# Will this change to a Trainium2 kernel pass its check?

The kernel runs 3 model parts in a row (ast, sdxl, stablelm) on the 8 cores of one Trainium2 chip. It is written with Tile and Bass and kept as a source tree under src/, which a build step joins into one file. The check builds it, runs it in the instruction-level simulator with the race detector on, and compares the outputs with a reference. The source before the change passes.

## The change

~~~diff
--- a/src/ast/attention.py
+++ b/src/ast/attention.py
@@ -17,7 +17,7 @@
     bias, banks = p.wide_of("b_o", i), k.arena.banks[4:6]
     seeds = [seed(k, bank, bias[:, at : at + n], (0, p.x[:, at : at + n])) for (_, _, at, n), bank in zip(PIECES, banks)]
     k.stream.ahead = 4
-    k.stream.window((19, 22)[i], (k.pe, k.pe.at))
+    k.stream.window((13, 15)[i], (k.pe, k.pe.at))
     filler()
     project(k, p, f"ast{i}_o", p.mix_in, PIECES, banks, seeds, HEADS.phases(p.got), meanwhile)
 
--- a/src/ast/layer.py
+++ b/src/ast/layer.py
@@ -18,7 +18,6 @@
         warm(5)
         p.early.turn(k.arena.banks[0])
     def first_steps():
-        p.ones = ones_row(k, p.K, slice(0, HEADS.units), cleared)
         p.x_mark = k.dve, k.dve.tick(nc.vector.tensor_copy(p.x[:, :WIDTH], p.x_in[:]))
     def clear_rest():
         rest = slice(HEADS.units, 5)
@@ -27,7 +26,9 @@
     for i in range(LAYERS):
         x = p.x_in if i == 0 else p.x
         if i == 0:
+            p.zeros = 0
             qkv(k, p, i, x, in_norm, dict(pair_a=first_steps, die_a=lambda: p.cols.turn(k.arena.banks[7])))
+            p.ones = ones_row(k, p.K, slice(0, HEADS.units), cleared)
         else:
             qkv(k, p, i, x, warm, dict(pair_a=lambda: memory.turn(k, sdxl)))
             tally, mark = k.exchange.left("die_b")
--- a/src/ast/mlp.py
+++ b/src/ast/mlp.py
@@ -21,7 +21,7 @@
         windows={},
     )
     share(k, p, norm, p.x, filler)
-    k.stream.window((21, 29)[i], (k.dve, k.dve.at), (k.act, k.act.at))
+    k.stream.window((27, 29)[i], (k.dve, k.dve.at), (k.act, k.act.at))
     if after_share:
         after_share()
     hidden(k, p, c, between)
--- a/src/common/attend.py
+++ b/src/common/attend.py
@@ -22,7 +22,7 @@
             k.stream.window(windows[2], (k.pe, k.pe.at + 8))
         if last:
             p.got["past"] = ex.past()
-    ready = [(k.pool, p.ones), *p.k_marks]
+    ready = [(k.pool, p.zeros), *p.k_marks]
     for eng in (nc.scalar, nc.vector):
         for name in heads.arrivals():
             ex.sent(name).wait(eng, ex.sent(name).at)
@@ -30,7 +30,7 @@
     att.run(ready, p, after_unit, v_bias)
     for name in heads.arrivals():
         p.got[name] = ex.got(name)
-    p.ones = zero_row(k, p.Q)
+    p.zeros = zero_row(k, p.Q)
     if gelu:
         nc.scalar.preload_act_table(ACTF.Gelu_apprx_tanh)
 class Attention:
@@ -71,6 +71,7 @@
             else:
                 rest.step(name)
         scores(2)
+        self.k.pool.wait(self.k.nc.tensor, p.ones)
         self.block(0, 0, 0)
         self.row(0, 1)
         self.block(0, 0, 1)
--- a/src/schedule.py
+++ b/src/schedule.py
@@ -48,7 +48,7 @@
             q.load_angles(k, nc.sync)
         stages = [lambda: s.cols.turn(k.arena.banks[6]), *lm_plan.constants(k, q, *k.arena.banks[6:8])]
         ast.run(k, a, warm, constants, more_loads, stages, s)
-        sdxl.attention(k, s, a.y0, a.x_mark, a.ones, lambda: ast.gather(k, a, y0_all))
+        sdxl.attention(k, s, a.y0, a.x_mark, a.zeros, lambda: ast.gather(k, a, y0_all))
         sdxl.rest(k, s, a.y0, lambda: lm.clear(k, q), lm.in_mlp(k, q), lambda: lm.early_biases(k, q))
         lm.norm(k, q)
         sdxl.gather(k, s, y1_all)
--- a/src/sdxl/layer.py
+++ b/src/sdxl/layer.py
@@ -5,8 +5,8 @@
 from src.sdxl.cross_attention import cross
 from src.sdxl.mlp import mlp
 from src.sdxl.self_attention import out, qkv
-def attention(k, p, y0, x_mark, ones, gather):
-    p.x_mark, p.ones = x_mark, ones
+def attention(k, p, y0, x_mark, zeros, gather):
+    p.x_mark, p.zeros, p.ones = x_mark, zeros, 0
     qkv(k, p, y0)
     attend(k, p, HEADS, windows=(13, 26, 13), after_v=gather, gelu=False)
 def rest(k, p, y0, after_share, steps, meanwhile):
~~~

## Review

The diff splits p.ones into p.ones and p.zeros, and attend.py now waits for p.ones on the tensor engine only after scores(2). This look reads the attend file around those hunks: what does run do before the new wait?

~~~text
$ cat -n src/common/attend.py | sed -n '1,80p'
1	from src.common.dims import ACTF, ALU, AXIS, BF16, DIE, HEAD, P, SCALE, UNIT
2	from src.common.consts import zero_row
3	from src.common.heads import mix_plan
4	from src.common.tally import Slot
5	def attend(k, p, heads, windows, after_v=None, gelu=True, v_bias=None):
6	    ex, nc = k.exchange, k.nc
7	    att = Attention(k, heads, p)
8	    k.stream.ahead = 4
9	    k.stream.window(windows[0], *p.k_marks)
10	    def v_sent():
11	        k.stream.ahead = 6
12	        k.stream.window(windows[1], *p.v_marks)
13	        if after_v:
14	            after_v()
15	    def after_unit(u):
16	        ex.drain("k0", "k", "v")
17	        for tally in (k.act, k.dve):
18	            tally.wait(nc.gpsimd, tally.at)
19	        last = u == heads.units - 1
20	        ex.send(heads.arrival(u), mix_plan(heads, u, p.mixT, p.mix_in), distances=range(DIE))
21	        if u == 0:
22	            k.stream.window(windows[2], (k.pe, k.pe.at + 8))
23	        if last:
24	            p.got["past"] = ex.past()
25	    ready = [(k.pool, p.ones), *p.k_marks]
26	    for eng in (nc.scalar, nc.vector):
27	        for name in heads.arrivals():
28	            ex.sent(name).wait(eng, ex.sent(name).at)
29	    p.rest.on_sent = v_sent
30	    att.run(ready, p, after_unit, v_bias)
31	    for name in heads.arrivals():
32	        p.got[name] = ex.got(name)
33	    p.ones = zero_row(k, p.Q)
34	    if gelu:
35	        nc.scalar.preload_act_table(ACTF.Gelu_apprx_tanh)
36	class Attention:
37	    def __init__(self, k, heads, p):
38	        self.k, self.h = k, heads
39	        self.Q, self.K, self.V, self.mixT, self.PT, self.mixn = p.Q, p.K, p.V, p.mixT, p.PT, p.mixn
40	        b = k.arena.banks
41	        self.s_banks, self.t_banks, self.a_bank, self.r_bank = b[0:4], b[4:6], b[6], b[7]
42	        self.turn_bank = Slot(self.r_bank.ap[:HEAD])
43	        self.turn_bank.credits = list(self.r_bank.credits)
44	        self.nm2, self.nmb, self.recs = p.maxima
45	        self.maxima, self.rows, self.row_read, self.t_marks, self.norm_marks = {}, {}, {}, {}, {}
46	        self.scored = self.exps = 0
47	    def run(self, ready, p, after_unit, v_bias):
48	        self.p, self.far_k, self.after_unit, self.v_bias = p, (p.got["k0"], p.got["k"]), after_unit, v_bias
49	        self.q_marks, rest = p.q_marks, p.rest
50	        last = self.last = self.h.units - 1
51	        steps = [(u, tb, half) for u in range(1, last + 1) for tb in range(3) for half in range(2)]
52	        later = list(rest.s.later)
53	        def meanwhile():
54	            if later:
55	                for name in later.pop(0):
56	                    rest.step(name)
57	        def scores(n=1):
58	            for step in steps[:n]:
59	                self.score(*step)
60	            del steps[:n]
61	        for name in rest.s.start:
62	            if name in ("own", "far"):
63	                for tally, mark in ready:
64	                    tally.wait(self.k.nc.tensor, mark)
65	                for tb in range(3):
66	                    self.half(tb, int(name == "far"))
67	            elif name == "row":
68	                self.row(0, 0)
69	            elif name == "warm":
70	                self.k.warm(2, self.r_bank)
71	            else:
72	                rest.step(name)
73	        scores(2)
74	        self.block(0, 0, 0)
75	        self.row(0, 1)
76	        self.block(0, 0, 1)
77	        meanwhile()
78	        scores(2)
79	        self.block(0, 1, 0)
80	        self.row(0, 2)
~~~

The lines show scores(2) at line 73 and the start loop with half run on the ready marks, so these precede the moved wait; self.score and self.half lie further down. Which K and Q rows does half use before line 74?

~~~text
$ cat -n src/common/attend.py | sed -n '80,159p'
80	        self.row(0, 2)
81	        self.block(0, 1, 1)
82	        meanwhile()
83	        scores(2)
84	        self.block(0, 2, 0)
85	        meanwhile()
86	        self.block(0, 2, 1)
87	        scores(2)
88	        self.row(1)
89	        scores(2)
90	        for u in range(1, last):
91	            first = u == 1
92	            self.chunk(u, 0)
93	            scores()
94	            self.before_last(u - 1)
95	            self.chunk(u, 1)
96	            if not first:
97	                self.finish(u - 1)
98	            scores()
99	            self.chunk(u, 2)
100	            if first:
101	                self.block_values(0, 0, self.a_bank)
102	            scores()
103	            self.chunk(u, 3)
104	            if first:
105	                self.block_values(0, 1, self.a_bank)
106	            scores()
107	            self.chunk(u, 4)
108	            if first:
109	                self.finish(0)
110	            scores()
111	            if not first:
112	                self.values(u, 0)
113	                self.values(u, 1)
114	            self.row(u + 1)
115	            self.chunk(u, 5)
116	            if first:
117	                self.values(u, 0)
118	                self.values(u, 1)
119	            self.values(u, 2)
120	            self.turn(u - 1)
121	            self.values(u, 3)
122	            scores()
123	        keep_up = lambda: self.k.warm(1, self.s_banks[3], 2 * P)
124	        self.block(last, 0, 0)
125	        self.before_last(last - 1)
126	        self.block(last, 0, 1)
127	        self.finish(last - 1)
128	        self.block(last, 1, 0)
129	        keep_up()
130	        self.block_values(last, 0, self.s_banks[0])
131	        self.block(last, 1, 1)
132	        keep_up()
133	        self.turn(last - 1)
134	        self.block(last, 2, 0)
135	        keep_up()
136	        self.block_values(last, 1, self.s_banks[1])
137	        self.block(last, 2, 1)
138	        keep_up()
139	        self.block_values(last, 2, self.s_banks[2])
140	        p.almost = self.k.pe, self.k.pe.at
141	        self.k.warm(2, self.t_banks[0], 2 * P)
142	        self.block_turn((0, 1), self.turn_bank, False)
143	        self.block_turn((2,), self.s_banks[3], True)
144	        self.r_bank.credits += self.turn_bank.credits
145	    def query(self, u, tb):
146	        tally, mark = self.q_marks[u]
147	        tally.wait(self.k.nc.tensor, mark)
148	        return self.Q[:, u * UNIT + tb * P : u * UNIT + (tb + 1) * P]
149	    def half(self, tb, half):
150	        k, nc = self.k, self.k.nc
151	        bank = k.arena.banks[self.p.rest.s.half_banks[tb]]
152	        if half == 1:
153	            self.far_k[0][0].wait(nc.tensor, self.far_k[0][1])
154	        q = self.query(0, tb)
155	        bank.claim(nc.tensor)
156	        k.pe.wait(nc.vector, k.pe.tick(nc.tensor.matmul(bank.ap[:, :UNIT], lhsT=q, rhs=self.K[:, half, 0, :], start=True, stop=True)))
157	        k.dve.tick(nc.vector.tensor_reduce(self.nm2[:, 0, tb, half : half + 1], bank.ap[:, :UNIT], axis=AXIS.X, op=ALU.max, negate=True))
158	        bank.give(k.dve)
159	        if half == 1:
~~~

The diff renames marks to p.ones and p.zeros and uses ones_row and zero_row from the hunks of src/ast/layer.py and src/common/attend.py. This look asks where in src/ these names are set and read, including places that the diff leaves unchanged.

~~~text
$ grep -rnE '\.ones|zeros|ones_row|zero_row|x_mark|cleared' src
src/sdxl/self_attention.py:26:    tally, mark = p.x_mark
src/sdxl/layer.py:8:def attention(k, p, y0, x_mark, ones, gather):
src/sdxl/layer.py:9:    p.x_mark, p.ones = x_mark, ones
src/sdxl/layer.py:20:    tally, mark = p.x_mark
src/sdxl/memory.py:14:    p.ones_mark = k.pool.tick(nc.gpsimd.memset(p.Vc[:, :, HEAD:], 1.0))
src/sdxl/memory.py:75:    k.pool.wait(k.nc.vector, p.ones_mark)
src/schedule.py:51:        sdxl.attention(k, s, a.y0, a.x_mark, a.ones, lambda: ast.gather(k, a, y0_all))
src/common/core.py:18:        self.ones = self.arena.kept("ones", [1, OWN], BF16)
src/common/core.py:23:        self.dve.tick(self.nc.vector.memset(self.ones[:], 1.0))
src/common/mlp.py:36:    tally, mark = p.x_mark
src/common/consts.py:61:def ones_row(k, K, units, cleared):
src/common/consts.py:62:    k.dve.wait(k.nc.gpsimd, cleared)
src/common/consts.py:65:def zero_row(k, Q):
src/common/attend.py:2:from src.common.consts import zero_row
src/common/attend.py:25:    ready = [(k.pool, p.ones), *p.k_marks]
src/common/attend.py:33:    p.ones = zero_row(k, p.Q)
src/common/residual.py:7:    m = k.pe.tick(nc.tensor.matmul(bank.ap[:OWN, : bias.shape[-1]], lhsT=k.ones[:], rhs=bias, start=True, stop=True))
src/common/residual.py:55:    p.x_mark = k.act, k.act.tick(nc.scalar.copy(x[:, at : at + cols], bank.ap[:OWN, :cols]))
src/common/residual.py:57:    k.norm.placed.append((at, *p.x_mark))
src/common/residual.py:60:            measure(k, x[:, a:z], *p.x_mark)
src/ast/layer.py:5:from src.common.consts import clear_qk, ones_row
src/ast/layer.py:12:    cleared = k.dve.at
src/ast/layer.py:21:        p.ones = ones_row(k, p.K, slice(0, HEADS.units), cleared)
src/ast/layer.py:22:        p.x_mark = k.dve, k.dve.tick(nc.vector.tensor_copy(p.x[:, :WIDTH], p.x_in[:]))
src/ast/layer.py:26:        ones_row(k, p.K, rest, k.dve.at)
src/ast/layer.py:51:    tally, mark = p.x_mark
src/ast/attention.py:15:    tally, mark = p.x_mark
src/stablelm/plan.py:14:    t = np.zeros((P, 2 * P), np.float32)
~~~

Lines 149 to 157 show half multiplying Q by K[:, half, 0, :] over all partitions; the first grep shows ones_row at src/common/consts.py line 61 and zero_row at line 65. Which row do they write on which engine, what clears Q and K before, and can an unset ones row alter the product of half?

~~~text
$ cat -n src/common/consts.py | sed -n '35,75p'
35	                n = src.shape[-1] // P
36	                self.k.side(self.name, self.rows[at : at + n, :], src.rearrange("(n p) -> n p", p=P), queue)
37	    def turn(self, bank):
38	        k, nc = self.k, self.k.nc
39	        k.loaded(self.name, nc.tensor)
40	        k.pool.wait(nc.tensor, k.ident_mark)
41	        bank.claim(nc.tensor)
42	        out = bank.ap.bitcast(BF16)[:, : self.total]
43	        m = k.pe.tick(nc.tensor.transpose(out, self.rows[: self.total, :], k.ident[: self.total, : self.total]))
44	        k.pe.wait(nc.vector, m)
45	        m = k.dve.tick(nc.vector.tensor_copy(self.cols[:], out))
46	        bank.give(k.dve)
47	        for eng in (nc.vector, nc.scalar):
48	            k.dve.wait(eng, m)
49	    def by_layer(self, key, layer, n):
50	        at = self.first[key] + 2 * n + layer
51	        return self.cols[:, at : at + 1]
52	    def get(self, key, start=0, n=1):
53	        key, layer = key if key not in self.first else (key, 0)
54	        at = self.first[key] + layer * self.layer_cols[key] + start
55	        return self.cols[:, at : at + n]
56	def clear_qk(k, Q, K, V, units):
57	    nc = k.nc
58	    k.dve.tick(nc.vector.memset(V[:, 0, :, units, HEAD:], 1.0))
59	    k.dve.tick(nc.vector.memset(Q[64:P, units.start * UNIT : units.stop * UNIT], 0.0))
60	    k.dve.tick(nc.vector.memset(K[64:P, :, units], 0.0))
61	def ones_row(k, K, units, cleared):
62	    k.dve.wait(k.nc.gpsimd, cleared)
63	    k.pool.wait(k.nc.gpsimd, k.pool.at)
64	    return k.pool.tick(k.nc.gpsimd.memset(K[64:65, :, units], 1.0))
65	def zero_row(k, Q):
66	    nc = k.nc
67	    k.pe.wait(nc.gpsimd, k.pe.at)
68	    k.pool.wait(nc.gpsimd, k.pool.at)
69	    return k.pool.tick(nc.gpsimd.memset(Q[64:65], 0.0))
~~~

The grep of src/ shows ones_row and x_mark in src/ast/layer.py, where the diff moves the ones_row call from the pair_a hook to after qkv. What do clear_qk, cleared and clear_rest do there, in which order do they run, and which k.dve.at do cleared and clear_rest take?

~~~text
$ cat -n src/ast/layer.py | sed -n '1,60p'
1	from src.ast.attention import out, qkv
2	from src.ast.config import HEADS, LAYERS, OWN_BLOCKS, WIDTH
3	from src.ast.mlp import mlp
4	from src.common.attend import attend
5	from src.common.consts import clear_qk, ones_row
6	from src.common.dims import HEAD, OWN
7	from src.common.norm import measure
8	from src.sdxl import memory
9	def run(k, p, warm, constants, more_loads, stages, sdxl):
10	    nc = k.nc
11	    clear_qk(k, p.Q, p.K, p.V, slice(0, HEADS.units))
12	    cleared = k.dve.at
13	    loaded = k.loaded("x", nc.vector)
14	    for a in (0, 384):
15	        measure(k, p.x_in[:, a : a + 384], *loaded)
16	    k.warm(8, k.arena.banks[5])
17	    def in_norm():
18	        warm(5)
19	        p.early.turn(k.arena.banks[0])
20	    def first_steps():
21	        p.ones = ones_row(k, p.K, slice(0, HEADS.units), cleared)
22	        p.x_mark = k.dve, k.dve.tick(nc.vector.tensor_copy(p.x[:, :WIDTH], p.x_in[:]))
23	    def clear_rest():
24	        rest = slice(HEADS.units, 5)
25	        clear_qk(k, p.Q, p.K, p.V, rest)
26	        ones_row(k, p.K, rest, k.dve.at)
27	    for i in range(LAYERS):
28	        x = p.x_in if i == 0 else p.x
29	        if i == 0:
30	            qkv(k, p, i, x, in_norm, dict(pair_a=first_steps, die_a=lambda: p.cols.turn(k.arena.banks[7])))
31	        else:
32	            qkv(k, p, i, x, warm, dict(pair_a=lambda: memory.turn(k, sdxl)))
33	            tally, mark = k.exchange.left("die_b")
34	            tally.wait(nc.sync, mark)
35	            more_loads()
36	        v_bias = lambda u, i=i: p.cols.by_layer("b_v", i, u)[:HEAD]
37	        attend(k, p, HEADS, windows=(0, 22, 0), v_bias=v_bias)
38	        if i == 0:
39	            constants()
40	        if i == 0:
41	            out(k, p, i, lambda: k.warm(4, k.arena.banks[3]), lambda: k.warm(2, k.arena.banks[3]))
42	        else:
43	            out(k, p, i, lambda: memory.make(k, sdxl, stages[:3]))
44	        if i == 1:
45	            sdxl.load_wide(k, ("b_o",))
46	        if i == 0:
47	            mlp(k, p, i, False, warm, clear_rest)
48	        else:
49	            mlp(k, p, i, True, warm, between={OWN_BLOCKS - 1: lambda: [stage() for stage in stages[3:]]})
50	def gather(k, p, y0_all):
51	    tally, mark = p.x_mark
52	    tally.wait(k.nc.gpsimd, mark)
53	    k.exchange.send("y0", lambda me, to: [(p.y0[:, :], y0_all[me * OWN : (me + 1) * OWN, :])] if to == 0 else [])
54	    k.exchange.got("y0")
~~~

Line 157 of src/common/attend.py stores the negated maxima after the product of half. What do the remaining part of half, and row, score, block and the chunks read of Q and K, and where does the ones row of K enter?

~~~text
$ cat -n src/common/attend.py | sed -n '159,238p'
159	        if half == 1:
160	            k.dve.wait(nc.vector, k.dve.at)
161	            nm = self.nm2[:, 0, tb]
162	            self.maxima[0, tb] = k.dve.tick(nc.vector.tensor_tensor(self.nmb[:, 0, tb : tb + 1], nm[:, 0:1], nm[:, 1:2], op=ALU.min))
163	    def score(self, u, tb, half):
164	        k, nc = self.k, self.k.nc
165	        self.scored += half == 0
166	        first = 2 * ((self.scored + 1) % 2)
167	        pair, q = self.s_banks[first : first + 2], self.query(u, tb)
168	        pair[half].claim(nc.tensor)
169	        if half == 1:
170	            self.far_k[1][0].wait(nc.tensor, self.far_k[1][1])
171	        ins = nc.tensor.matmul(pair[half].ap[:, :UNIT], lhsT=q, rhs=self.K[:, half, u, :], start=True, stop=True)
172	        if half == 0:
173	            return
174	        k.pe.wait(nc.vector, k.pe.tick(ins))
175	        if u >= 2:
176	            k.pe.wait(nc.vector, self.row_read[u - 2])
177	        src = k.arena.psum[:, first : first + 2, :UNIT]
178	        self.maxima[u, tb] = k.dve.tick(nc.vector.tensor_reduce(self.nmb[:, u % 2, tb : tb + 1], src, axis=AXIS.XY, op=ALU.max, negate=True))
179	        for bank in pair:
180	            bank.give(k.dve)
181	    def row(self, u, block=None):
182	        k, nc = self.k, self.k.nc
183	        blocks = range(3) if block is None else (block,)
184	        k.dve.wait(nc.tensor, self.maxima[u, blocks[-1]])
185	        self.r_bank.claim(nc.tensor)
186	        out = self.r_bank.ap[HEAD : HEAD + 1]
187	        for tb in blocks:
188	            ins = nc.tensor.matmul(out[:, tb * P : (tb + 1) * P], lhsT=self.nmb[:, u % 2, tb : tb + 1], rhs=k.ident[:], start=True, stop=True)
189	        self.row_read[u] = k.pe.tick(ins)
190	        k.pe.wait(nc.scalar, k.pe.at)
191	        a, z = blocks[0] * P, (blocks[-1] + 1) * P
192	        m = k.act.tick(nc.scalar.copy(self.Q[HEAD : HEAD + 1, u * UNIT + a : u * UNIT + z], out[:, a:z]))
193	        for tb in blocks:
194	            self.rows[u, tb] = m
195	        self.r_bank.give(k.act)
196	    def keys(self, u, c):
197	        half, c = divmod(c, 3)
198	        return self.K[:, half, u, c * P : (c + 1) * P]
199	    def exp_bank(self):
200	        self.exps += 1
201	        bank = self.t_banks[self.exps % 2]
202	        bank.claim(self.k.nc.tensor)
203	        return bank
204	    def exp(self, step, ins, bank, src, dst):
205	        k, nc, u = self.k, self.k.nc, step[0]
206	        k.pe.wait(nc.scalar, k.pe.tick(ins))
207	        self.PT[u % 2].claim(nc.scalar)
208	        self.t_marks[step] = k.act.tick(nc.scalar.activation(dst, src, ACTF.Exp, scale=SCALE))
209	        bank.give(k.act)
210	    def chunk(self, u, c):
211	        k, nc = self.k, self.k.nc
212	        k.act.wait(nc.tensor, self.rows[u, 2])
213	        bank = self.exp_bank()
214	        ins = nc.tensor.matmul(bank.ap[:, :UNIT], lhsT=self.keys(u, c), rhs=self.Q[:, u * UNIT : (u + 1) * UNIT], start=True, stop=True)
215	        self.exp((u, c), ins, bank, bank.ap[:, :UNIT], self.PT[u % 2].ap[:, c, :])
216	    def block(self, u, tb, half):
217	        k, nc = self.k, self.k.nc
218	        k.act.wait(nc.tensor, self.rows[u, tb])
219	        bank, q = self.exp_bank(), self.query(u, tb)
220	        for c in range(3):
221	            ins = nc.tensor.matmul(bank.ap[:, c * P : (c + 1) * P], lhsT=self.keys(u, 3 * half + c), rhs=q, start=True, stop=True)
222	        src = bank.ap[:, :UNIT].rearrange("p (c n) -> p c n", c=3)
223	        self.exp((u, tb, half), ins, bank, src, self.PT[u % 2].ap[:, 3 * half : 3 * half + 3, tb * P : (tb + 1) * P])
224	    def wait_values(self, far):
225	        for tally, mark in self.p.v_marks:
226	            tally.wait(self.k.nc.tensor, mark)
227	        if far:
228	            tally, mark = self.p.got["v"]
229	            tally.wait(self.k.nc.tensor, mark)
230	    def sum(self, u, tb, c, out, start, stop):
231	        lhsT, v = self.PT[u % 2].ap[:, c, tb * P : (tb + 1) * P], self.V[:, c // 3, c % 3, u, : HEAD + 1]
232	        return self.k.nc.tensor.matmul(out, lhsT=lhsT, rhs=v, start=start, stop=stop, skip_group_check=True)
233	    def values(self, u, c):
234	        k, n = self.k, HEAD + 1
235	        if c == 0:
236	            self.a_bank.claim(k.nc.tensor)
237	        k.act.wait(k.nc.tensor, self.t_marks[u, c])
238	        for tb in range(3):
~~~

ones_row writes K[64:65, :, units] on gpsimd for every listed unit, while half (line 156) and score (line 171) read all partitions of K ahead of the moved wait. Row 64 of Q is 0 then, so values look unharmed; a race stays possible. Where does src/ name HEADS, K, k_marks and q_marks?

~~~text
$ grep -rnE 'Heads\(|HEADS =|start|half_banks|"K"|k_marks|q_marks|\.K\b' src
src/sdxl/config.py:11:HEADS = Heads(5)
src/sdxl/mlp.py:58:                ins = nc.tensor.matmul(bank.ap[:, :cols], lhsT=lhsT, rhs=w[:, m % 5, at : at + cols], start=m == 0, stop=m == OWN_BLOCKS - 1)
src/sdxl/plan.py:37:        self.Q, self.K, self.V, self.PT, self.mixn, self.mix_in = ast.Q, ast.K, ast.V, ast.PT, ast.mixn, ast.mix_in
src/sdxl/memory.py:47:        ins = k.nc.tensor.matmul(out, lhsT=p.memT[:, c, :], rhs=w[:, c, :], start=c == 0, stop=c == MEM_CHUNKS - 1)
src/sdxl/cross_attention.py:23:                ins = nc.tensor.matmul(out, lhsT=lhsT, rhs=k.norm.hT[:, c, :], start=(n, j) == (0, 0), stop=n == CHUNKS - 1, skip_group_check=True)
src/sdxl/cross_attention.py:45:        ins = nc.tensor.matmul(bank.ap[:OWN, j * MEM : (j + 1) * MEM], lhsT=p.q2[:, pair, side, :], rhs=p.KTc[:, pair, :], start=True, stop=True)
src/sdxl/cross_attention.py:75:            nc.tensor.matmul(out, lhsT=p.KTc[:, pair, :], rhs=p.q2[:, pair].rearrange("p s n -> p (s n)"), start=True, stop=False)
src/sdxl/cross_attention.py:76:            ins = nc.tensor.matmul(out, lhsT=p.onehot[:, pair - first, :], rhs=p.nmcT[:, g, :], start=False, stop=True)
src/sdxl/cross_attention.py:91:            h = heads.start + 4 * half + j
src/sdxl/cross_attention.py:92:            ins = nc.tensor.matmul(bank.ap[:OWN, j * V_COLS : (j + 1) * V_COLS], lhsT=p.PTc[:, h, :], rhs=p.Vc[:, h, :V_COLS], start=True, stop=True)
src/sdxl/cross_attention.py:146:    start = lambda n: seed(k, banks[n], bias[:, cols[n]], (0, p.x[:, cols[n]]))
src/sdxl/cross_attention.py:147:    seeds = [start(0)]
src/sdxl/cross_attention.py:150:    seeds += [start(1), start(2)]
src/sdxl/cross_attention.py:153:    seeds.append(start(3))
src/schedule.py:36:        k.start_warm()
src/schedule.py:38:        k.norm.start(k)
src/schedule.py:72:            (queue or tc.nc.sync).dma_start(out=out, in_=src)
src/common/norm.py:13:    def start(self, k):
src/common/arena.py:92:        self.start = nc.sbuf_base - TOTAL if nc.sbuf_base >= TOTAL else 0
src/common/arena.py:99:        t = self.nc.alloc_sbuf_tensor_at(name, list(shape), dtype, offset=self.start + offset)
src/common/core.py:21:    def start_warm(self):
src/common/core.py:32:            nc.tensor.matmul(bank.ap[:, :cols], lhsT=self.idle[:, :P], rhs=self.idle[:, :cols], start=True, stop=True)
src/common/core.py:36:        self.loads[name].tick((queue or self.nc.sync).dma_start(out=out, in_=in_), 16)
src/common/stream.py:55:            size = e.bytes if isinstance(e, Side) else e.bytes // e.chunks * (e.ahead[0].stop - e.ahead[0].start)
src/common/stream.py:99:            tally.tick(self.eng.dma_start(out=out, in_=in_), 16)
src/common/stream.py:106:        g, first = divmod(chunks.start, self.group)
src/common/stream.py:107:        return [(slice(0, P), chunks, self.w[:, g, first : first + chunks.stop - chunks.start])]
src/common/mlp.py:56:                bank.ap[:, :OWN], lhsT=weights(k, c, names[i], m, j), rhs=p.hT_all[:, 0, j, :], start=n == 0, stop=n == len(p.h_ready) - 1
src/common/mlp.py:85:                            start=j == 0,
src/common/consts.py:52:    def get(self, key, start=0, n=1):
src/common/consts.py:54:        at = self.first[key] + layer * self.layer_cols[key] + start
src/common/consts.py:59:    k.dve.tick(nc.vector.memset(Q[64:P, units.start * UNIT : units.stop * UNIT], 0.0))
src/common/exchange.py:82:    first, n = side.start_partition(), side.shape[0]
src/common/attend.py:9:    k.stream.window(windows[0], *p.k_marks)
src/common/attend.py:25:    ready = [(k.pool, p.ones), *p.k_marks]
src/common/attend.py:39:        self.Q, self.K, self.V, self.mixT, self.PT, self.mixn = p.Q, p.K, p.V, p.mixT, p.PT, p.mixn
src/common/attend.py:49:        self.q_marks, rest = p.q_marks, p.rest
src/common/attend.py:61:        for name in rest.s.start:
src/common/attend.py:146:        tally, mark = self.q_marks[u]
src/common/attend.py:151:        bank = k.arena.banks[self.p.rest.s.half_banks[tb]]
(103 lines in all)
~~~

attend.py line 25 hands the pair of k.pool and a mark to a tally wait, and the change makes that mark 0 in AST layer 0. How do wait and tick of a tally work in src/common/tally.py: does a wait for 0 emit anything, and which semaphore do the increments reach?

~~~text
$ grep -rnE '.*' src/common/tally.py
1:class Tally:
2:    def __init__(self, tc, name):
3:        self.sem = tc.alloc_semaphore(name)
4:        self.at = 0
5:        self.seen = {}
6:    def tick(self, ins, by=1):
7:        ins.then_inc(self.sem, by)
8:        self.at += by
9:        return self.at
10:    def expect(self, by):
11:        self.at += by
12:        return self.at
13:    def wait(self, eng, mark):
14:        if mark > self.seen.get(eng.engine, 0):
15:            eng.wait_ge(self.sem, mark)
16:            self.seen[eng.engine] = mark
17:class Slot:
18:    def __init__(self, ap):
19:        self.ap = ap
20:        self.credits = []
21:    def claim(self, eng):
22:        for tally, mark in self.credits:
23:            tally.wait(eng, mark)
24:        self.credits = []
25:    def give(self, tally, mark=None):
26:        self.credits.append((tally, tally.at if mark is None else mark))
~~~

src/common/tally.py line 14 answers the wait question: a mark of 0 emits no wait. So line 64 of attend.py gives PE no Pool order in layer 0, and k_marks, q_marks and far_k remain. HEADS comes from src/ast/config.py, imported in src/ast/layer.py line 2; how many units does it give, and which steps stand in the start list?

~~~text
$ cat -n src/ast/config.py | sed -n '1,40p'
1	from src.common.heads import Heads
2	LAYERS = 2
3	WIDTH = 768
4	CHUNKS = 6
5	OWN_BLOCKS = 12
6	DOWN = 6
7	UP = 3
8	PIECES = (("", 0, 0, 384), ("", 384, 384, 384))
9	NORM_BANKS = ((0, 2, False), (2, 3, True), (3, 5, False), (5, 6, True))
10	EPS = 1e-5
11	HEADS = Heads(3)
12	BANKS = ((0, 1, 2), (4, 5, 6), (0, 1, 3))
13	START = ("q", "own", "v", "v", "v", "warm", "far", "v", "row")
~~~

The wide grep stopped at 40 of 103 lines and did not show where k_marks and q_marks are set. In which files are they, far_k and rest set, and on which tallies do they count?

~~~text
$ grep -rnE 'k_marks|q_marks|p\.rest|ones\b.*=|\"own\"|\.got\[|, K\b|p\.K\b' src
src/sdxl/config.py:13:START, LATER = ("v", "v", "own", "q", "far", "v", "row", "v"), (("q",),)
src/sdxl/layer.py:9:    p.x_mark, p.ones = x_mark, ones
src/sdxl/mlp.py:31:    tally, mark = p.got["past"]
src/sdxl/memory.py:54:    p.got["memory"] = k.exchange.got("memory")
src/sdxl/memory.py:57:    tally, mark = p.got["memory"]
src/sdxl/memory.py:73:    tally, mark = p.got["memory"]
src/schedule.py:39:        a.got["past"] = k.exchange.past()
src/common/arena.py:31:    ones=(34176, 192),
src/common/core.py:18:        self.ones = self.arena.kept("ones", [1, OWN], BF16)
src/common/mlp.py:33:        p.got[name] = ex.got(name)
src/common/mlp.py:62:            tally, mark = p.got[got]
src/common/consts.py:56:def clear_qk(k, Q, K, V, units):
src/common/consts.py:61:def ones_row(k, K, units, cleared):
src/common/attend.py:9:    k.stream.window(windows[0], *p.k_marks)
src/common/attend.py:24:            p.got["past"] = ex.past()
src/common/attend.py:25:    ready = [(k.pool, p.ones), *p.k_marks]
src/common/attend.py:29:    p.rest.on_sent = v_sent
src/common/attend.py:32:        p.got[name] = ex.got(name)
src/common/attend.py:33:    p.ones = zero_row(k, p.Q)
src/common/attend.py:39:        self.Q, self.K, self.V, self.mixT, self.PT, self.mixn = p.Q, p.K, p.V, p.mixT, p.PT, p.mixn
src/common/attend.py:48:        self.p, self.far_k, self.after_unit, self.v_bias = p, (p.got["k0"], p.got["k"]), after_unit, v_bias
src/common/attend.py:49:        self.q_marks, rest = p.q_marks, p.rest
src/common/attend.py:62:            if name in ("own", "far"):
src/common/attend.py:146:        tally, mark = self.q_marks[u]
src/common/attend.py:151:        bank = k.arena.banks[self.p.rest.s.half_banks[tb]]
src/common/attend.py:228:            tally, mark = self.p.got["v"]
src/common/qkv.py:14:    p.q_marks, p.flat_marks = {}, {}
src/common/qkv.py:17:    p.rest = Rest(k, p, s, banks)
src/common/qkv.py:27:        tally, mark = p.got[got]
src/common/qkv.py:41:                send(k, p, "k0", far_plan(slice(0, 1), K=p.K), (k.dve,))
src/common/qkv.py:43:            tally, mark = p.got["past"]
src/common/qkv.py:46:                p.rest.step("v")
src/common/qkv.py:47:    p.k_marks = [(k.dve, k.dve.at), (k.act, k.act.at)]
src/common/qkv.py:48:    send(k, p, "k", far_plan(slice(1, units), K=p.K))
src/common/qkv.py:53:    p.got[name] = k.exchange.got(name)
src/common/qkv.py:81:        dst = p.K[0:HEAD, 0, u, :] if name == "k" else p.Q[0:HEAD, u * UNIT : (u + 1) * UNIT]
src/common/qkv.py:88:            p.q_marks[u] = tally, tally.at
src/common/qkv.py:133:            p.got["v"] = k.exchange.got("v")
src/common/heads.py:37:def far_plan(units, K=None, V=None, chunk=None):
src/common/residual.py:7:    m = k.pe.tick(nc.tensor.matmul(bank.ap[:OWN, : bias.shape[-1]], lhsT=k.ones[:], rhs=bias, start=True, stop=True))
(62 lines in all)
~~~

src/ast/config.py line 13 starts with q and own and has far before row, and HEADS has 3 units. The grep shows k_marks at src/common/qkv.py line 47 on k.dve and k.act, ahead of the k send at line 48, and q_marks at line 88. What stands ahead of the moved memset on gpsimd, which rows are written, and does anything carry Pool order to PE?

~~~text
$ cat -n src/common/qkv.py | sed -n '10,89p'
10	        self.contents = [("k", u) for u in range(units)] + [("q", u) for u in range(units)]
11	        self.k_blocks = (units + 1) // 2
12	def kqv(k, p, s, hooks={}):
13	    units, ex, T, pool = s.heads.units, k.exchange, k.nc.tensor, k.nc.gpsimd
14	    p.q_marks, p.flat_marks = {}, {}
15	    p.got.pop("v", None)
16	    banks = [k.arena.banks[i] for i in s.kq_banks]
17	    p.rest = Rest(k, p, s, banks)
18	    flat_free = [(k.pe, k.pe.at), ex.left("sum")]
19	    for slots, got in GROUPS:
20	        if got in hooks:
21	            hooks[got]()
22	        if not got:
23	            own(k, p, s, banks)
24	            spread(k, p, slots[0], [*flat_free, *((tally, mark) for _, tally, mark in p.h_ready)])
25	            continue
26	        k.warm(s.warm[GROUPS.index((slots, got)) - 1], k.arena.banks[5])
27	        tally, mark = p.got[got]
28	        tally.wait(T, mark)
29	        spread(k, p, slots[0], [(tally, mark)])
30	        last = slots is GROUPS[-1][0]
31	        if last:
32	            for eng in (k.nc.vector, k.nc.scalar):
33	                for sent in map(ex.sent, ("k0", "k")):
34	                    sent.wait(eng, sent.at)
35	        for b in range(s.k_blocks):
36	            mark = block(k, p, s, b, slots, banks[b])
37	            if not last:
38	                continue
39	            evacuate(k, p, s, b, banks[b], mark)
40	            if b == 0:
41	                send(k, p, "k0", far_plan(slice(0, 1), K=p.K), (k.dve,))
42	        if got == "pair_a":
43	            tally, mark = p.got["past"]
44	            tally.wait(pool, mark)
45	            for _ in range(2):
46	                p.rest.step("v")
47	    p.k_marks = [(k.dve, k.dve.at), (k.act, k.act.at)]
48	    send(k, p, "k", far_plan(slice(1, units), K=p.K))
49	def send(k, p, name, plan, tallies=None):
50	    for tally in tallies or (k.dve, k.act):
51	        tally.wait(k.nc.gpsimd, tally.at)
52	    k.exchange.send(name, plan, distances=(DIE,))
53	    p.got[name] = k.exchange.got(name)
54	def own(k, p, s, banks):
55	    T, last = k.nc.tensor, len(p.h_ready) - 1
56	    for n, (c, tally, mark) in enumerate(p.h_ready):
57	        tally.wait(T, mark)
58	        w = k.stream.use_chunk(f"{s.layer}_kq", c)
59	        for b, bank in enumerate(banks):
60	            if n == 0:
61	                bank.claim(T)
62	            ins = T.matmul(bank.ap[:, :OWN], lhsT=w[:, b * P : (b + 1) * P], rhs=p.hTq[:, 0, c, :], start=n == 0, stop=n == last)
63	    k.pe.tick(ins)
64	def spread(k, p, slot, ready):
65	    for tally, mark in ready:
66	        tally.wait(k.nc.vector, mark)
67	    p.flat_marks[slot] = k.dve.tick(k.nc.vector.tensor_copy(p.h_flat[:, :, slot * OWN : (slot + 1) * OWN], p.hTq[:, slot]))
68	def block(k, p, s, b, slots, bank):
69	    w = k.stream.use(f"{s.layer}_kq")
70	    a, z = slots[0], slots[-1] + 1
71	    out = bank.ap[:, a * OWN : z * OWN].rearrange("p (s t) -> p s t", t=OWN)
72	    for c in range(s.chunks):
73	        ins = k.nc.tensor.matmul(out, lhsT=w[:, c, b * P : (b + 1) * P], rhs=p.hTq[:, a:z, c, :], start=c == 0, stop=c == s.chunks - 1)
74	    return k.pe.tick(ins)
75	def evacuate(k, p, s, b, bank, mark, engines=None):
76	    nc = k.nc
77	    for side, (eng, tally) in enumerate(engines or ((nc.vector, k.dve), (nc.scalar, k.act))):
78	        name, u = s.contents[2 * b + side]
79	        rows = slice(side * HEAD, (side + 1) * HEAD)
80	        k.pe.wait(eng, mark)
81	        dst = p.K[0:HEAD, 0, u, :] if name == "k" else p.Q[0:HEAD, u * UNIT : (u + 1) * UNIT]
82	        src, bias = bank.ap[rows, :UNIT], s.bias(b)[rows] if s.bias else None
83	        if eng is nc.vector:
84	            tally.tick(nc.vector.tensor_copy(dst, src) if bias is None else nc.vector.tensor_scalar(dst, src, bias, None, ALU.add))
85	        else:
86	            tally.tick(nc.scalar.copy(dst, src) if bias is None else nc.scalar.activation(dst, src, ACTF.Identity, bias=bias))
87	        if name == "q":
88	            p.q_marks[u] = tally, tally.at
89	        bank.give(tally)
~~~

Half and score read row 64 of K on PE while the memset writes it on gpsimd, so the outcome hangs on what the check counts as a race. This look asks how the docs describe the race detector: does an unordered write after or before a read on another engine count?

~~~text
$ grep -rnE '[Rr]ace|happens.before|vector clock' docs
(library or docs, not printed)
~~~

src/common/qkv.py lines 48 to 53 put the k send ahead of the moved memset on gpsimd, and no wait in the lines read carries the moved memset's Pool mark to PE before own; K copies take rows 0:HEAD. The detector's rules in the docs stayed unread, so that stays open. The stream window counts and the SDXL mark of 0 are open too. Does the check report K row 64?

## Verdict

1. The change moves the AST layer 0 memset of K[64:65, :, 0:3] from the pair_a hook to after qkv, and sets p.zeros to 0.
2. Before, attend.py lines 62-64 made PE wait for the memset's k.pool mark before half. Now Tally.wait emits nothing for mark 0; the k.pool wait for p.ones stands after scores(2), before block.
3. START has "own" and "far" before "row". half (line 156) reads K[:, half, 0, :] and score (line 171) reads K[:, half, u, :] on PE, row 64 included. k_marks and q_marks count k.dve and k.act; gpsimd waits for k_marks in send (qkv.py 48-53) and writes row 64 afterwards. PE's waits before own contain no Pool increment made after the memset. The far waits come after own. Nothing orders memset and own half: this hazard should fire.
4. Values: clear_qk makes Q[64:P] zero, and row writes Q row 64 of unit 0 only in its own blocks, so the product likely stays equal whether K row 64 holds 0 or 1. That does not order the access.
5. Blocks and chunks stand after the new wait, so their row 64 is closed. In layer 1 p.zeros is the zero_row mark.
6. SDXL with p.ones = 0 waits for a.zeros; ones_row for the rest precedes the later zero_row in traced order on Pool, with a wait for k.pool.at, so that mark likely covers it. The stream windows and the detector's rules were not read and stay open; a deadlock or refusal there weighs less than the race in step 3.

Forecast: data race.

## The check

~~~text
tile_stack_ast_sdxl_stablelm.py: 37 modules, 2747 lines
E   concourse.bass_interp.WorkerRaceCondition: Worker process crashed during simulation: 1 (exit code 1), 2 (exit code 1), 3 (exit code 1), 4 (exit code 1), 5 (exit code 1), 6 (exit code 1), 7 (exit code 1), 8 (exit code 1)
E   Worker 1 raised bass_rust.RaceCondition: Single-core race (core 0)
E   WRITE(timed_kernel/K_110) without proper synchronization with prior op READ(timed_kernel/K_110) which is PE instruction #98, but this WRITE is only synchronized with PE instructions through #89.
E   Prior Instruction I-2320 :  PE Matmult out=[dt.float32@psum_set+1536:[[4096, 128], [1, 384]]] in=[dt.bfloat16@timed_kernel/K_110_set:[[3840, 128], [1, 384]], dt.bfloat16@timed_kernel/Q_109_set+256:[[1920, 128], [1, 128]]] start_tensor_calc=True stop_tensor_calc=True tile_size=(128, 128) tile_position=(0, 0)  update:S[pe_done]++1 layer=timed_kernel
E   Current Instruction I-2302 :  PL Memset wait:S[pool_done]>=4 out=[dt.bfloat16@timed_kernel/K_110_set+245760:[[3840, 1], [1920, 2], [1, 1152]]] mode=Const constant=16256  update:S[pool_done]++1 layer=timed_kernel
E   Prior READ AP: PhysicalAccessPattern(ap=[[3840, 128], [1, 384]], offset=0, dtype=dt.bfloat16, dynamic_ap_info=None, memref='timed_kernel/K_110', memsetref='timed_kernel/K_110_set', shape_register=None, bass_ap=None)
E   Current WRITE AP: PhysicalAccessPattern(ap=[[3840, 1], [1920, 2], [1, 1152]], offset=245760, dtype=dt.bfloat16, dynamic_ap_info=None, memref='timed_kernel/K_110', memsetref='timed_kernel/K_110_set', shape_register=None, bass_ap=None)
E   Shadow view of prior READ:204
E   Shadow view of current WRITE:233
E   Prior Instruction Traceback:
E     File "test_sim_stack_ast_sdxl_stablelm.py", line 1161, in test_tile_stack_ast_sdxl_stablelm
E       _rtest()
E     File "test_sim_stack_ast_sdxl_stablelm.py", line 867, in test_tile_stack_ast_sdxl_stablelm
E       _ret = tile_stack_ast_sdxl_stablelm_kernel(tc, ins, outs)
E     File "src/main.py:36, in tile_stack_ast_sdxl_stablelm_kernel
E       schedule__run(tc, ins, outs)
E     File "src/schedule.py:50, in schedule__run
E       ast_layer__run(k, a, warm, constants, more_loads, stages, s)
E     File "src/ast/layer.py:38, in ast_layer__run
E       common_attend__attend(k, p, ast_config__HEADS, windows=(0, 22, 0), v_bias=v_bias)
E     File "src/common/attend.py:30, in common_attend__attend
E       att.run(ready, p, after_unit, v_bias)
E     File "src/common/attend.py:66, in run
E       self.half(tb, int(name == "far"))
E     File "src/common/attend.py:157, in half
E       k.pe.wait(nc.vector, k.pe.tick(nc.tensor.matmul(bank.ap[:, :common_dims__UNIT], lhsT=q, rhs=self.K[:, half, 0, :], start=True, stop=True)))
E   Current Instruction Traceback:
E     File "test_sim_stack_ast_sdxl_stablelm.py", line 1161, in test_tile_stack_ast_sdxl_stablelm
E       _rtest()
E     File "test_sim_stack_ast_sdxl_stablelm.py", line 867, in test_tile_stack_ast_sdxl_stablelm
E       _ret = tile_stack_ast_sdxl_stablelm_kernel(tc, ins, outs)
E     File "src/main.py:36, in tile_stack_ast_sdxl_stablelm_kernel
E       schedule__run(tc, ins, outs)
E     File "src/schedule.py:50, in schedule__run
E       ast_layer__run(k, a, warm, constants, more_loads, stages, s)
E     File "src/ast/layer.py:31, in ast_layer__run
E       p.ones = common_consts__ones_row(k, p.K, slice(0, ast_config__HEADS.units), cleared)
E     File "src/common/consts.py:64, in common_consts__ones_row
E       return k.pool.tick(k.nc.gpsimd.memset(K[64:65, :, units], 1.0))
E   caused by RuntimeError: in instruction I-2302: OpDebugInfo(OpDebugInfoData { op_name: None, tensorizer_id: None, filename: Some("tile_stack_ast_sdxl_stablelm.py"), lineno: Some(99), bass_funcname: Some("common_consts__ones_row"), kernel_name: Some("test_tile_stack_ast_sdxl_stablelm:timed_kernel"), 
E   (The other workers' errors are in this exception's `raised`, and on stderr.)
1 failed
~~~

## Finding the cause

The output confirms the race: half at src/common/attend.py lines 156 and 157 reads 128 partitions of K, and the memset of K row 64 (consts.py line 64) is not ordered with it. The grep put far_plan at src/common/heads.py line 37. Which rows of K does the send, now ahead of the memset in qkv.py line 48, read and write?

~~~text
$ cat -n src/common/heads.py | sed -n '1,60p'
1	from src.common.dims import DIE, HEAD, OWN, P, UNIT
2	V_COLS = HEAD + 2
3	class Heads:
4	    def __init__(self, units):
5	        self.units = units
6	    def spot(self, rank, unit):
7	        rank, pairs = rank % DIE, self.units // 2
8	        return (DIE * pairs + rank // 2, rank % 2) if unit == self.units - 1 else (pairs * rank + unit // 2, unit % 2)
9	    def arrival(self, unit):
10	        return "mix_last" if unit == self.units - 1 else f"mix{unit // 2}"
11	    def arrivals(self):
12	        return list(dict.fromkeys(self.arrival(u) for u in range(self.units)))
13	    def phases(self, got):
14	        chunks = {}
15	        for unit in range(self.units):
16	            chunks.setdefault(self.arrival(unit), set()).update(self.spot(rank, unit)[0] for rank in range(DIE))
17	        return [(sorted(c), got[name]) for name, c in chunks.items()]
18	    def mix_col(self, unit):
19	        return UNIT * (unit // 2)
20	    def mix_rows(self, unit):
21	        return slice(HEAD, P) if unit % 2 else slice(0, HEAD)
22	class HeadRows:
23	    def __init__(self, w, heads, col=0, cols=None):
24	        cols = cols or w.shape[-1]
25	        self.shape, self.heads = (P, 2 * heads.units, cols), heads
26	        self.ap = w[:, col : col + cols]
27	    def parts(self, chunks):
28	        pairs, first = self.heads.units // 2, chunks.start
29	        assert chunks.stop == first + 2
30	        if first == DIE * pairs:
31	            late = self.ap.rearrange("(q r x) m -> r x q m", q=2, r=2)[:, (self.heads.units - 1) * HEAD :]
32	            return [(slice(half * HEAD, (half + 1) * HEAD), chunks, late[half]) for half in range(2)]
33	        by_rank = self.ap.rearrange("(r x) m -> x r m", r=DIE)
34	        if pairs == 1:
35	            return [(slice(0, P), chunks, by_rank[:P, first : first + 2])]
36	        return [(slice(0, P), chunks, by_rank[: 2 * P, first // 2].rearrange("(j p) m -> p j m", j=2))]
37	def far_plan(units, K=None, V=None, chunk=None):
38	    def plan(me, to):
39	        if K is not None:
40	            flat = lambda half: K[0:HEAD, half, units, :].rearrange("p u t -> p (u t)")
41	        else:
42	            flat = lambda half: V[:, half, chunk, units, :].rearrange("p u e -> p (u e)")
43	        return [(flat(0), flat(1))]
44	    return plan
45	def mix_plan(h, unit, mixT, mix_in):
46	    def plan(me, to):
47	        (chunk, half), at = h.spot(me, unit), h.mix_col(unit) + OWN * (me ^ to)
48	        return [(mixT[h.mix_rows(unit), at : at + OWN], mix_in[half * HEAD : (half + 1) * HEAD, chunk, :])]
49	    return plan
50	def token_runs(rank, first=0, count=OWN, at=None):
51	    start = OWN * rank + first if at is None else at
52	    out, done = [], 0
53	    while done < count:
54	        chunk, p = divmod(start + done, P)
55	        n = min(count - done, P - p)
56	        out.append((first + done, n, chunk, p))
57	        done += n
58	    return out
~~~

The race touches row 64 alone, and a product over rows 0:HEAD would leave that row out. Where in src/ does PE already contract over fewer than 128 partitions, and does any such matmul set a tile position or size?

~~~text
$ grep -rnE 'matmul\(.*(:HEAD|ones|HEAD\])|tile_position|tile_size|row_group' src
src/common/residual.py:7:    m = k.pe.tick(nc.tensor.matmul(bank.ap[:OWN, : bias.shape[-1]], lhsT=k.ones[:], rhs=bias, start=True, stop=True))
~~~

A 64-partition contraction changes the PE tile that the message prints as (128, 128). What do the library sources say of the default tile_size for fewer partitions?

~~~text
$ grep -rnE 'tile_size.*(64|partition|row)|tile_position.*(default|None|row)' lib/concourse
(library or docs, not printed)
~~~

half at lines 154 to 156 of src/common/attend.py and score at lines 167 to 171 take q from query; the printed diff adds one wait, so line numbers moved by one. This look asks how the changed file now stands around the wait for p.ones.

~~~text
$ cat -n src/common/attend.py | sed -n '61,80p'
61	        for name in rest.s.start:
62	            if name in ("own", "far"):
63	                for tally, mark in ready:
64	                    tally.wait(self.k.nc.tensor, mark)
65	                for tb in range(3):
66	                    self.half(tb, int(name == "far"))
67	            elif name == "row":
68	                self.row(0, 0)
69	            elif name == "warm":
70	                self.k.warm(2, self.r_bank)
71	            else:
72	                rest.step(name)
73	        scores(2)
74	        self.k.pool.wait(self.k.nc.tensor, p.ones)
75	        self.block(0, 0, 0)
76	        self.row(0, 1)
77	        self.block(0, 0, 1)
78	        meanwhile()
79	        scores(2)
80	        self.block(0, 1, 0)
~~~

far_plan lines 40 and 43 answer the row question: the K send covers rows 0:HEAD, not row 64. The src/ grep pattern showed one matmul over fewer partitions, residual.py line 7, with no tile position; the lib grep gave no default for tile_size. Does a product over rows 0:HEAD in half and score remove the reported conflict with the late memset?

The message names the gpsimd memset of K[64:65, :, units] (src/common/consts.py line 64, called from src/ast/layer.py line 31) as a write not ordered with PE instruction 98, the matmul of half reading K over 128 partitions. The change moved that memset behind qkv and replaced p.ones by p.zeros = 0 in ready; Tally.wait emits nothing for 0, and PE first waits for p.ones after scores(2). The own products and the first scores therefore read row 64 while gpsimd may write it. Q row 64 is zero there, so the row adds nothing to these products. The readers have no need of it: both can contract over rows 0:HEAD, which leaves the memset off their path and keeps the late wait ahead of block, the first reader that uses the row.

~~~diff
--- a/src/common/attend.py
+++ b/src/common/attend.py
@@ -154,7 +154,7 @@
             self.far_k[0][0].wait(nc.tensor, self.far_k[0][1])
         q = self.query(0, tb)
         bank.claim(nc.tensor)
-        k.pe.wait(nc.vector, k.pe.tick(nc.tensor.matmul(bank.ap[:, :UNIT], lhsT=q, rhs=self.K[:, half, 0, :], start=True, stop=True)))
+        k.pe.wait(nc.vector, k.pe.tick(nc.tensor.matmul(bank.ap[:, :UNIT], lhsT=q[:HEAD], rhs=self.K[:HEAD, half, 0, :], start=True, stop=True)))
         k.dve.tick(nc.vector.tensor_reduce(self.nm2[:, 0, tb, half : half + 1], bank.ap[:, :UNIT], axis=AXIS.X, op=ALU.max, negate=True))
         bank.give(k.dve)
         if half == 1:
@@ -169,7 +169,7 @@
         pair[half].claim(nc.tensor)
         if half == 1:
             self.far_k[1][0].wait(nc.tensor, self.far_k[1][1])
-        ins = nc.tensor.matmul(pair[half].ap[:, :UNIT], lhsT=q, rhs=self.K[:, half, u, :], start=True, stop=True)
+        ins = nc.tensor.matmul(pair[half].ap[:, :UNIT], lhsT=q[:HEAD], rhs=self.K[:HEAD, half, u, :], start=True, stop=True)
         if half == 0:
             return
         k.pe.wait(nc.vector, k.pe.tick(ins))
~~~

The race on K row 64 likely goes, since half and score no longer touch it and block waits for p.ones. The values likely match the reference, because Q row 64 is zero in those products. The changed stream windows, and the detector's handling of a 64-row PE tile, remain the open risks.

~~~text
tile_stack_ast_sdxl_stablelm.py: 37 modules, 2747 lines
Relative error of output 0 in the simulator: 3.935e-03
Relative error of output 1 in the simulator: 4.765e-03
Relative error of output 2 in the simulator: 5.059e-03
1 passed
~~~

The fix was run again with one part left out at a time (lines of the changed kernel):
- src/common/attend.py:157: needed; without it: E   concourse.bass_interp.WorkerRaceCondition: Worker process crashed during simulation: 1 (exit code 1), 2 (exit code 1), 3 (exit code 1), 4 (exit code 1), 5 (exit code 1), 6 (exit code 1), 7 (exit c
- src/common/attend.py:172: needed; without it: E   concourse.bass_interp.WorkerRaceCondition: Worker process crashed during simulation: 2 (exit code 1), 4 (exit code 1), 7 (exit code 1)

## Why

In src/ast/layer.py the change moves the gpsimd memset of K[64:65, :, 0:3] (ones_row) from the pair_a hook to after qkv, and p.zeros becomes 0. Tally.wait emits nothing for mark 0, so in AST layer 0 the k.pool wait for that memset comes only after scores(2). half and the first two score steps read all partitions of K before it. The changed kernel raised RaceCondition: the memset's write against half's read, PE instruction 98. Limiting both reads to rows 0:HEAD passed; leaving out either edit brought WorkerRaceCondition back. No run separates the later memset from the later wait.

In AST layer 0, PE reads of K row 64 ahead of the k.pool wait for the ones_row memset failed; the versions that passed had that wait ahead of every such read there.

Read before the verdict: src/common/attend.py:1-80, src/common/attend.py:80-159, src/common/consts.py:35-75, src/ast/layer.py:1-60, src/common/attend.py:159-238, src/ast/config.py:1-40, src/common/qkv.py:10-89.
